# Will this change to a Trainium2 kernel pass its check?

The kernel runs 3 model parts in a row (whispe, codegen350, persimmon) on the 8 cores of one Trainium2 chip. It is written with Tile and Bass and kept as a source tree under src/, which a build step joins into one file. The check builds it, runs it in the instruction-level simulator with the race detector on, and compares the outputs with a reference. The source before the change passes.

## The change

~~~diff
--- a/src/codegen350/qkv.py
+++ b/src/codegen350/qkv.py
@@ -3,7 +3,7 @@
 from src.common.kit import ALU, BF, block, heads
 from src.common.stream import landed
 T0 = 3
-def project(K, b):
+def project(K, b, which=range(3)):
     S, m = K.sem, K.mem
     K.pe.wait_ge(*quadnorm.arrived(K, 3 + b))
     if b == 0:
@@ -13,8 +13,9 @@
         K.pe.wait_ge(S.rq, 2)
         K.pe.wait_ge(S.ve, 1)
     outs = (m.bank(2)[:, 0:256], m.bank(2)[:, 256:512], m.bank(3)[:, 0:256])
-    for out, w, name in zip(outs, (m.wq2, m.wk2, m.wv2), ("wq", "wk", "wv")):
-        K.pe.wait_ge(*landed(K, load(name)))
+    for x in which:
+        out, w = outs[x], (m.wq2, m.wk2, m.wv2)[x]
+        K.pe.wait_ge(*landed(K, load(("wq", "wk", "wv")[x])))
         for c in range(CHUNKS):
             ins = K.pe.matmul(out, lhsT=w[:, c, :], rhs=quadnorm.gathered(K, b, c), start=c == 0, stop=c == CHUNKS - 1)
         ins.then_inc(S.q, 1)
@@ -65,8 +66,5 @@
     K.act.wait_ge(S.vtt, b + 1)
     K.act.copy(out=m.v[:, 2 * b : 2 * b + 2, :, 0:64], in_=out.rearrange("p (T h c) -> p T h c", T=2, h=2)).then_inc(S.ve, 1)
 def wait_heads(K):
-    S = K.sem
-    K.pe.wait_ge(S.rr, 4)
-    K.pe.wait_ge(S.aug, AUG0 + 8)
-    K.pe.wait_ge(S.ve, 2)
+    K.pe.wait_ge(K.sem.aug, AUG0 + 8)
 
--- a/src/common/arena.py
+++ b/src/common/arena.py
@@ -36,11 +36,11 @@
     ("swap", [128, 128], BF), ("s16", [128, 16], F32), ("s32", [128, 32], F32), ("half", [128, 1], F32),
     ("veca", [9, 256], BF), ("vecb", [24, 256], BF), ("cola", [128, 4, 9], F32), ("colb", [128, 4, 24], F32),
     ("bd12", [33, 1024], BF),
-    ("vecq", [128, 256], BF), ("spread", [128, 128], BF), ("tableq", [128, 4, 256], BF),
+    ("tableq", [128, 4, 256], BF),
     ("cos", [128, 512], BF), ("sin", [128, 512], BF), ("rcos", [128, 4, 16], BF), ("rsin", [128, 4, 16], BF),
     ("stat1", [128, 6, 2, 6], F32), ("mv1", [128, 6, 2], F32), ("rstd1", [128, 6], F32),
     ("qn", [128, 768], BF), ("kn", [128, 768], BF), ("qa", [128, 2, 768], BF), ("ka", [128, 2, 768], BF), ("v", [128, 6, 2, 65], BF),
-    ("mcol", [128, 2, 4], BF), ("pT", [128, 4, 2, 256], BF), ("rsum", [128, 4], F32),
+    ("mcol", [128, 2, 4], BF), ("mpart", [128, 2, 2], BF), ("pT", [128, 4, 2, 256], BF), ("rsum", [128, 4], F32),
     ("mix", [128, 5, 2, 128], BF), ("mixT", [128, 2, 256], BF), ("mixg", [32, 3, 8, 128], BF), ("mixgT", [128, 2, 8, 32], BF), ("xq", [128, 3, 256], BF), ("z", [128, 3, 256], F32),
     ("stat", [128, 6, 6], F32), ("mv", [128, 6, 2], F32), ("var", [128, 6], F32), ("rstd", [128, 6], F32),
     ("cent", [128, 2, 256], F32), ("hq", [128, 2, 256], BF), ("hT", [128, 6, 256], BF),
--- a/src/common/attention.py
+++ b/src/common/attention.py
@@ -28,7 +28,7 @@
     if A.causal:
         for h in range(2):
             K.pe.matmul(out[h][:, q0:top], lhsT=m.ident[:], rhs=m.mask_qk[:], start=False, stop=True).then_inc(S.sc, 1)
-    K.dve.wait_ge(S.sc, 4 * r + 2 * T + 2)
+    K.dve.wait_ge(S.sc, 4 * r + 2 * T - 2)
     width = 1024 if A.keys > 512 else 512
     step = (banks[1] - banks[0]) * 512 // width
     first = banks[0] * 512 // width
--- a/src/common/consts.py
+++ b/src/common/consts.py
@@ -1,4 +1,4 @@
-from src.common.kit import ALU, AX, BF, F32, row, rows_of
+from src.common.kit import ALU, AX, BF, F32, row
 def units(K):
     nc, m = K.nc, K.mem
     nc.gpsimd.memset(m.ident[:], 1.0)
@@ -24,10 +24,6 @@
         eng.memset(t[64:128].rearrange("p h t -> p (h t)").bitcast(F32), 0.0)
     nc.gpsimd.memset(m.ka[64:65, :, :], 1.0)
     nc.gpsimd.memset(m.v[:, :, :, 64:65], 1.0)
-    for a in range(4):
-        rows = rows_of(a)
-        unit = m.ident[rows, 32 * a : 32 * a + 4][0:4].unsqueeze(2).broadcast_to([4, 4, 32])
-        nc.gpsimd.tensor_copy(out=m.spread[rows][0:4].rearrange("p (j t) -> p j t", j=4), in_=unit)
 def vectors(K):
     nc, m, ins = K.nc, K.mem, K.ins
     w = lambda n: ins["whispe_" + n]
@@ -37,8 +33,6 @@
     load(m.veca[8:9, 0:128], row(w("b_q")))
     load(m.veca[8:9, 128:256], row(w("b_k")))
     load(m.bv1[:], row(w("b_v")))
-    for a, n in enumerate(("whispe_g_m", "whispe_b_m", "codegen350_g_a", "codegen350_b_a")):
-        load(m.vecq[rows_of(a)][0:4], ins[n].rearrange("(j c) -> j c", j=4))
     at = 0
     for n in ("whispe_b_up", "codegen350_b_up", "persimmon_b_up", "persimmon_g_m", "persimmon_b_m"):
         src = ins[n].rearrange("(r c) -> r c", c=256)
--- a/src/common/sems.py
+++ b/src/common/sems.py
@@ -2,12 +2,12 @@
 LOCAL = """
     st pw1 nrm tr hev hevv
     q qe aug
-    sc mx mr mq s2 ex av rs mix
+    sc sc0 mx mp mr mq s2 ex av rs mix
     mt mg zp zc
     dv cmb cmo vr pw hq tq hs
     up ge dn ea ev
     fo yq
-    col colv tab tp4 tq4
+    col colv tab
     rq sw t2 r1 rr vt vtt ve
     sq fa fu bc br be bs bu
     f3 y3
--- a/src/common/vectors.py
+++ b/src/common/vectors.py
@@ -1,11 +1,10 @@
-from src.common.kit import BF, rows_of
+from src.common.kit import BF
+from src.common.stream import landed
+from src.whispe.config import load
 def quad_tables(K):
-    S, m = K.sem, K.mem
     for a in range(4):
-        K.pe.matmul(m.bank(a)[:, 0:256], lhsT=m.spread[rows_of(a)][0:4], rhs=m.vecq[rows_of(a)][0:4], start=True, stop=True).then_inc(S.tp4, 1)
-    for a in (0, 2):
-        K.act.wait_ge(S.tp4, a + 2)
-        K.act.copy(out=m.tableq[:, a : a + 2, :], in_=m.bank(a, 2).rearrange("p (a c) -> p a c", a=2)[:, :, 0:256]).then_inc(S.tq4, 1)
+        for j in range(4):
+            K.dve.wait_ge(*landed(K, load(f"q{a}{j}")))
 def later_vectors(K):
     S, m = K.sem, K.mem
     out = m.bank(7).bitcast(BF)
--- a/src/schedule.py
+++ b/src/schedule.py
@@ -47,24 +47,20 @@
     qkv.project(K, 1)
     norm_in.gain(K, 2)
     keep(K, 1)
-    qkv.project(K, 2)
+    qkv.project_qk(K, 2)
+    qkv.first_scores(K, 0)
+    qkv.project_v(K, 2)
     keep(K, 2)
     exchange.hello(K)
     tables.widen(K)
-    K.pe.wait_ge(K.sem.hev, 20)
     K.pe.wait_ge(K.sem.hevv, 4)
-    K.pe.wait_ge(K.sem.qe, 8)
-    attention.score_half(K, A, 0, 0, 0)
+    qkv.first_scores(K, 1)
     K.pe.wait_ge(K.sem.qe, 9)
-    consts.warm(K, 8, 4)
-    attention.score_half(K, A, 0, 0, 1, banks=(4, 6), after=0)
-    K.pe.wait_ge(K.sem.mx, 2)
-    consts.warm(K, 8, 0)
-    vectors.quad_tables(K)
+    consts.warm(K, 12, 0)
     attention.maxima_row(K, A, 0, 0)
-    K.pe.wait_ge(K.sem.tq4, 2)
     attention.score_half(K, A, 1, 1, 0)
     vectors.later_vectors(K)
+    vectors.quad_tables(K)
     K.pe.wait_ge(K.sem.aug, 12)
 def stats(K, b):
     for i in (2 * b, 2 * b + 1):
@@ -106,7 +102,7 @@
     oproj.project(K, 1)
     quadnorm.combine(K, 1)
     oproj.finish(K, 1)
-    consts.warm(K, 24, 0)
+    consts.warm(K, 34, 0)
     for m in range(4):
         ffn1.up(K, 0, m)
         if m == 1:
@@ -154,8 +150,9 @@
         ffn1.deal(K, b, n)
 def codegen(K):
     A = second.HEADS
+    qkv2.project(K, 0, range(2))
     quadnorm.turn(K, 4, 1)
-    qkv2.project(K, 0)
+    qkv2.project(K, 0, range(2, 3))
     qkv2.take(K, 0)
     qkv2.rotate(K, 0)
     qkv2.turn_values(K, 0)
@@ -173,7 +170,8 @@
     out1.send(K, 1)
     ffn2.up(K, 1, 0)
     ffn2.gelu(K, 1, 0)
-    qkv2.wait_heads(K)
+    K.pe.wait_ge(K.sem.rr, 4)
+    K.pe.wait_ge(K.sem.ve, 2)
     attention.score_half(K, A, 3, 1, 0)
     ffn2.up(K, 1, 1)
     ffn2.gelu(K, 1, 1)
@@ -182,6 +180,7 @@
     ffn2.up(K, 0, 1, tiles=(0,))
     attention.maxima_row(K, A, 3, 1)
     ffn2.up(K, 0, 1, tiles=(1,))
+    qkv2.wait_heads(K)
     attention.piece(K, A, 3, 1, 0)
     attention.piece(K, A, 3, 1, 1)
     K.pe.wait_ge(K.sem.ge, 18)
@@ -250,10 +249,12 @@
             ffn3.down_first(K, n, T)
             if n and T:
                 out3.add(K, n - 1)
-                out3.send(K, n - 1)
+                if n < 3:
+                    out3.send(K, n - 1)
             if n >= 2 and T:
                 out3.landed_on(K, K.dve, n - 2)
             ffn3.down(K, n, T)
+    out3.send(K, 2)
     out3.add(K, 3)
     out3.send(K, 3)
 def landed_rows(K, eng, folds, got):
--- a/src/whispe/config.py
+++ b/src/whispe/config.py
@@ -2,7 +2,10 @@
 NAME = "whispe_"
 BLOCKS, TILES, CHUNKS = 3, 6, 8
 HEADS = Attention(keys=768, causal=False, piece0={0: 0, 1: 6, 2: 12}, score_banks=(0, 2), mix_bank=6)
-LOADS = "x0 x1 wq x2 x3 wk wv x4 x5 wo0 wo1 wo2 wo3 xq0 xq1 xq2 xq3 wu0 wu1 wd0 wd1".split()
+LOADS = [
+    *"x0 x1 wq x2 x3 wk wv x4 x5 wo0 wo1 wo2 wo3".split(), *(f"q{a}{j}" for a in range(4) for j in range(4)),
+    *"xq0 xq1 xq2 xq3 wu0 wu1 wd0 wd1".split(),
+]
 def load(name):
     return LOADS.index(name)
 
--- a/src/whispe/loads.py
+++ b/src/whispe/loads.py
@@ -1,5 +1,5 @@
 import concourse.bass as bass
-from src.common.kit import quarter, rows_of
+from src.common.kit import quarter, row, rows_of
 from src.common.stream import by_chunk, chunked
 def first_loads(K):
     m, w = K.mem, lambda n: K.ins["whispe_" + n]
@@ -10,9 +10,11 @@
     m, w = K.mem, lambda n: K.ins["whispe_" + n]
     pid = K.sp.partition_id()
     mine = w("x").rearrange("(b s t) n -> s t b n", b=3, s=8)[bass.ds(pid, 1)].rearrange("o t b n -> (o t) b n")
+    tables = [K.ins[n] for n in ("whispe_g_m", "whispe_b_m", "codegen350_g_a", "codegen350_b_a")]
     wo, wu, wd = w("w_o").rearrange("(s p) n -> p s n", s=8), by_chunk(w("w_up")), w("w_down").rearrange("(k p) n -> p k n", p=128)
     return [
         *[(m.wo1[:, s : s + 2], wo[:, s : s + 2]) for s in range(0, 8, 2)],
+        *[(m.tableq[rows_of(j), a], row(v, 256 * j, 256).broadcast_to([32, 256])) for a, v in enumerate(tables) for j in range(4)],
         *[(m.xq[rows_of(j)], mine[:, :, quarter(j)]) for j in range(4)],
         *[(chunked(m.wu1[:])[:, j : j + 2], wu[:, j : j + 2]) for j in (0, 2)],
         *[(m.wd1[:, k : k + 2], wd[:, k : k + 2]) for k in (0, 2)],
--- a/src/whispe/oproj.py
+++ b/src/whispe/oproj.py
@@ -44,7 +44,5 @@
     quadnorm.read(K, b, m.z[:, b, :])
 def finish(K, b):
     m = K.mem
-    if b == 0:
-        K.dve.wait_ge(K.sem.tq4, 2)
     quadnorm.finish(K, b, m.z[:, b, :], m.tableq[:, 0, :], m.tableq[:, 1, :])
 
--- a/src/whispe/qkv.py
+++ b/src/whispe/qkv.py
@@ -1,4 +1,4 @@
-from src.common.kit import ACT, block, halves_first, heads
+from src.common.kit import ACT, ALU, AX, block, halves_first, heads
 from src.common.stream import landed
 from src.whispe.config import load
 from src.whispe.norm_in import wait_chunk
@@ -7,6 +7,9 @@
 def bank_v(K, b):
     return K.mem.bank(6 + b % 2)[:, 0:256]
 def project(K, b):
+    project_qk(K, b)
+    project_v(K, b)
+def project_qk(K, b):
     S, m, o = K.sem, K.mem, bank_qk(K, b)
     if b == 2:
         K.pe.wait_ge(S.qe, 3)
@@ -17,6 +20,8 @@
                 wait_chunk(K, b, c)
             ins = K.pe.matmul(o[:, 256 * x : 256 * x + 256], lhsT=w[:, c, :], rhs=m.h1[:, c, block(b)], start=c == 0, stop=c == 7)
         ins.then_inc(S.q, 1)
+def project_v(K, b):
+    S, m = K.sem, K.mem
     K.pe.wait_ge(*landed(K, load("wv")))
     for T in range(2):
         out, at = bank_v(K, b)[:, 128 * T : 128 * T + 128], 256 * b + 128 * T
@@ -42,4 +47,29 @@
     K.pool.wait_ge(S.qe, 3 * b + x + 1)
     for h in range(2):
         K.pool.tensor_copy(out=apart[0:64, h, block(b)], in_=dst[heads(h), block(b)]).then_inc(S.aug, 1)
+FIRST_BANKS = ((2, 3), (5, 7))
+def first_scores(K, part):
+    S, m = K.sem, K.mem
+    k0, k1 = ((0, 512), (512, 768))[part]
+    K.pe.wait_ge(S.qe, (6, 8)[part])
+    if part == 0:
+        K.pe.wait_ge(S.hev, 16)
+    for T in range(2):
+        if part:
+            K.pe.wait_ge(S.mp, T + 1)
+        for h in range(2):
+            ins = K.pe.matmul(
+                m.bank(FIRST_BANKS[T][h])[:, 0 : k1 - k0], lhsT=m.qn[heads(h), 128 * T : 128 * T + 128], rhs=m.kn[heads(h), k0:k1], start=True, stop=True
+            )
+        ins.then_inc(S.sc0, 1)
+    for T in range(2):
+        K.dve.wait_ge(S.sc0, 2 * part + T + 1)
+        a, b = FIRST_BANKS[T]
+        both = m.psum[:].rearrange("q (x k) -> q x k", k=512)[:, a : b + 1 : b - a, 0 : k1 - k0]
+        out = m.mcol[:, 0, T::2] if part else m.mpart[:, T]
+        K.dve.tensor_reduce(out=out, in_=both, axis=AX.X, op=ALU.max, negate=True).then_inc(S.mp, 1)
+    if part:
+        K.dve.wait_ge(S.mp, 4)
+        cols = m.mcol[:, 0, :].rearrange("q (h T) -> q T h", h=2)
+        K.dve.tensor_tensor(out=cols, in0=cols, in1=m.mpart[:], op=ALU.min).then_inc(S.mx, 4)
 
~~~

## Review

Nothing has been printed yet besides the change itself. The first question is how src/schedule.py orders the calls on each engine around qkv.project, quad_tables and maxima_row before the change.

~~~text
$ cat -n src/schedule.py | sed -n '1,80p'
1	from src.codegen350 import config as second
2	from src.codegen350 import ffn as ffn2
3	from src.codegen350 import loads as loads2
4	from src.codegen350 import norm as norm2
5	from src.codegen350 import out as out2
6	from src.codegen350 import qkv as qkv2
7	from src.codegen350 import tables
8	from src.common import attention, consts, exchange, quadnorm, stream, vectors
9	from src.common.exchange import SENT, SHARED
10	from src.persimmon import config as third
11	from src.persimmon import ffn as ffn3
12	from src.persimmon import fuse
13	from src.persimmon import loads as loads3
14	from src.persimmon import norm as norm3
15	from src.persimmon import out as out3
16	from src.whispe import config as first
17	from src.whispe import ffn as ffn1
18	from src.whispe import loads as loads1
19	from src.whispe import norm_in, oproj, qkv
20	from src.whispe import out as out1
21	def prelude(K):
22	    consts.vectors(K)
23	    consts.units(K)
24	    consts.masks(K)
25	    consts.first_columns(K)
26	def whispe_heads(K):
27	    A = first.HEADS
28	    K.act.preload_act_table_set("exp_and_others")
29	    consts.warm(K, 44, 6)
30	    stats(K, 0)
31	    for i in (0, 1):
32	        norm_in.normalize(K, i)
33	        norm_in.turn(K, i)
34	    consts.warm(K, 12, 6)
35	    stats(K, 1)
36	    norm_in.gain(K, 0)
37	    for i in (2, 3):
38	        norm_in.normalize(K, i)
39	        norm_in.turn(K, i)
40	    stats(K, 2)
41	    qkv.project(K, 0)
42	    norm_in.gain(K, 1)
43	    keep(K, 0)
44	    for i in (4, 5):
45	        norm_in.normalize(K, i)
46	        norm_in.turn(K, i)
47	    qkv.project(K, 1)
48	    norm_in.gain(K, 2)
49	    keep(K, 1)
50	    qkv.project(K, 2)
51	    keep(K, 2)
52	    exchange.hello(K)
53	    tables.widen(K)
54	    K.pe.wait_ge(K.sem.hev, 20)
55	    K.pe.wait_ge(K.sem.hevv, 4)
56	    K.pe.wait_ge(K.sem.qe, 8)
57	    attention.score_half(K, A, 0, 0, 0)
58	    K.pe.wait_ge(K.sem.qe, 9)
59	    consts.warm(K, 8, 4)
60	    attention.score_half(K, A, 0, 0, 1, banks=(4, 6), after=0)
61	    K.pe.wait_ge(K.sem.mx, 2)
62	    consts.warm(K, 8, 0)
63	    vectors.quad_tables(K)
64	    attention.maxima_row(K, A, 0, 0)
65	    K.pe.wait_ge(K.sem.tq4, 2)
66	    attention.score_half(K, A, 1, 1, 0)
67	    vectors.later_vectors(K)
68	    K.pe.wait_ge(K.sem.aug, 12)
69	def stats(K, b):
70	    for i in (2 * b, 2 * b + 1):
71	        norm_in.stats(K, i)
72	def keep(K, b):
73	    for x in range(3):
74	        qkv.keep(K, b, x)
75	def whispe_rounds(K):
76	    A = first.HEADS
77	    ahead = {(0, 1): (1, 1), (0, 4): (2, 0), (1, 1): (2, 1)}
78	    for b in range(3):
79	        for k in range(6):
80	            attention.piece(K, A, b, b, k)
~~~

Lines 26-68 show qkv.project(K, 2), keep, score_half in two parts, quad_tables, maxima_row, score_half(1,1,0). Hazards to check: PSUM banks 2, 3, 5 and 7 in first_scores, the sc count shifted by four, mx rising by 4 at once. What does src/common/attention.py wait on?

~~~text
$ cat -n src/common/attention.py | sed -n '1,80p'
1	from dataclasses import dataclass
2	from src.common.kit import ACT, ALU, AX, BF, block, heads
3	SCALE = 0.125
4	@dataclass(frozen=True)
5	class Attention:
6	    keys: int
7	    causal: bool
8	    piece0: dict
9	    score_banks: tuple
10	    mix_bank: int
11	    def chunks(self, b):
12	        return min(2 * b + 2, self.keys // 128) if self.causal else self.keys // 128
13	    def first(self, b, k):
14	        return max(0, 128 * k - 256 * b) if self.causal else 0
15	def score_half(K, A, r, b, T, banks=None, after=None):
16	    S, m, banks = K.sem, K.mem, banks or A.score_banks
17	    q0 = 256 * b + 128 * T
18	    top = q0 + 128 if A.causal else A.keys
19	    out = [m.bank(banks[h], 2 if A.keys > 512 else 1) for h in range(2)]
20	    K.pe.wait_ge(S.mx, 4 * r + 2 * T if after is None else after)
21	    spans = [(k, min(top, k + 512)) for k in range(0, top, 512)]
22	    for k0, k1 in spans:
23	        for h in range(2):
24	            last = not A.causal and k1 == top
25	            ins = K.pe.matmul(out[h][:, k0:k1], lhsT=m.qn[heads(h), q0 : q0 + 128], rhs=m.kn[heads(h), k0:k1], start=True, stop=not A.causal or k1 < top)
26	            if last:
27	                ins.then_inc(S.sc, 1)
28	    if A.causal:
29	        for h in range(2):
30	            K.pe.matmul(out[h][:, q0:top], lhsT=m.ident[:], rhs=m.mask_qk[:], start=False, stop=True).then_inc(S.sc, 1)
31	    K.dve.wait_ge(S.sc, 4 * r + 2 * T + 2)
32	    width = 1024 if A.keys > 512 else 512
33	    step = (banks[1] - banks[0]) * 512 // width
34	    first = banks[0] * 512 // width
35	    both = m.psum[:].rearrange("q (x k) -> q x k", k=width)[:, first : first + step + 1 : step, 0:top]
36	    K.dve.tensor_reduce(out=m.mcol[:, r % 2, T::2], in_=both, axis=AX.X, op=ALU.max, negate=True).then_inc(S.mx, 2)
37	def maxima_row(K, A, r, b, bank=None):
38	    S, m, n = K.sem, K.mem, A.piece0[r]
39	    out = m.bank(4 + n % 2 if bank is None else bank).bitcast(BF)[64:65, 0:512]
40	    K.pe.wait_ge(S.mx, 4 * r + 4)
41	    if n >= 2 and bank is None:
42	        K.pe.wait_ge(S.ex, n - 1)
43	    for i in range(4):
44	        ins = K.pe.transpose(out[:, 128 * i : 128 * i + 128], m.mcol[:, r % 2, i : i + 1], m.ident[:])
45	    ins.then_inc(S.mr, 1)
46	    K.act.wait_ge(S.mr, r + 1)
47	    K.act.copy(out=m.qa[64:65, :, block(b)], in_=out.rearrange("o (h q) -> o h q", h=2)).then_inc(S.mq, 1)
48	def piece(K, A, r, b, k):
49	    S, m, n, f = K.sem, K.mem, A.piece0[r] + k, A.first(b, k)
50	    bank = m.bank(4 + n % 2)
51	    if k == 0:
52	        K.pe.wait_ge(S.mq, r + 1)
53	    if n >= 2:
54	        K.pe.wait_ge(S.ex, n - 1)
55	    diagonal = A.causal and 128 * k >= 256 * b
56	    K.pe.matmul(bank[:, 0:256], lhsT=m.ident[:], rhs=m.qn[:, 0:256], start=True, stop=True)
57	    for h in range(2):
58	        at = 256 * h + f
59	        ins = K.pe.matmul(bank[:, at : 256 * h + 256], lhsT=m.ka[:, h, 128 * k : 128 * k + 128], rhs=m.qa[:, h, 256 * b + f : 256 * b + 256], start=True, stop=not diagonal)
60	        if diagonal:
61	            ins = K.pe.matmul(bank[:, at : at + 128], lhsT=m.ident[:], rhs=m.mask_kq[:], start=False, stop=True)
62	    ins.then_inc(S.s2, 1)
63	    K.act.wait_ge(S.s2, n + 1)
64	    if n >= 4:
65	        K.act.wait_ge(S.av, n - 3)
66	    both = bank.rearrange("k (h q) -> k h q", h=2)
67	    K.act.activation(out=m.pT[:, n % 4, :, f:256], in_=both[:, :, f:256], func=ACT.Exp, scale=SCALE).then_inc(S.ex, 1)
68	def values(K, A, r, b, k):
69	    S, m, n = K.sem, K.mem, A.piece0[r] + k
70	    bank = m.bank(A.mix_bank)
71	    K.pe.wait_ge(S.ex, n + 1)
72	    if k == 0 and r:
73	        K.pe.wait_ge(S.mix, r)
74	        if r == 4:
75	            K.pe.wait_ge(S.mg, 4)
76	    for T in range(2):
77	        if A.causal and 128 * k >= 256 * b + 128 * (T + 1):
78	            continue
79	        for h in range(2):
80	            ins = K.pe.matmul(
~~~

The orders on schedule.py lines 26-68 are known. This read asks which banks, waits and increments src/whispe/qkv.py holds before the change, for bank_qk, bank_v, keep, qe, hev and hevv.

~~~text
$ cat -n src/whispe/qkv.py | sed -n '1,60p'
1	from src.common.kit import ACT, block, halves_first, heads
2	from src.common.stream import landed
3	from src.whispe.config import load
4	from src.whispe.norm_in import wait_chunk
5	def bank_qk(K, b):
6	    return K.mem.bank(4 + b % 2)
7	def bank_v(K, b):
8	    return K.mem.bank(6 + b % 2)[:, 0:256]
9	def project(K, b):
10	    S, m, o = K.sem, K.mem, bank_qk(K, b)
11	    if b == 2:
12	        K.pe.wait_ge(S.qe, 3)
13	    for x, (w, name) in enumerate(((m.wq1, "wq"), (m.wk1, "wk"))):
14	        K.pe.wait_ge(*landed(K, load(name)))
15	        for c in range(8):
16	            if x == 0:
17	                wait_chunk(K, b, c)
18	            ins = K.pe.matmul(o[:, 256 * x : 256 * x + 256], lhsT=w[:, c, :], rhs=m.h1[:, c, block(b)], start=c == 0, stop=c == 7)
19	        ins.then_inc(S.q, 1)
20	    K.pe.wait_ge(*landed(K, load("wv")))
21	    for T in range(2):
22	        out, at = bank_v(K, b)[:, 128 * T : 128 * T + 128], 256 * b + 128 * T
23	        K.pe.matmul(out, lhsT=m.ones[0:1, 0:128], rhs=m.bv1[:], start=True, stop=False)
24	        for c in range(8):
25	            ins = K.pe.matmul(out, lhsT=m.h1[:, c, at : at + 128], rhs=m.wv1[:, c, :], start=False, stop=c == 7)
26	    ins.then_inc(S.q, 1)
27	def keep(K, b, x):
28	    S, m = K.sem, K.mem
29	    K.act.wait_ge(S.q, 3 * b + max(x + 1, 2))
30	    if x == 2:
31	        K.act.copy(out=m.v[:, 2 * b : 2 * b + 2, :, 0:64], in_=bank_v(K, b).rearrange("p (T h c) -> p T h c", T=2, h=2)).then_inc(S.qe, 1)
32	        return
33	    dst, apart = ((m.qn, m.qa), (m.kn, m.ka))[x]
34	    bias = m.cola[:, 2 + x, 8:9]
35	    out = dst[:, block(b)]
36	    src = bank_qk(K, b)[:, 256 * x : 256 * x + 256]
37	    if x == 0:
38	        out, src = halves_first(out), src.rearrange("q (s T p) -> q s T p", s=8, T=2)
39	    K.act.activation(out=out, in_=src, func=ACT.Identity, bias=bias).then_inc(S.qe, 1)
40	    if b == 0:
41	        K.pool.wait_ge(S.pw1, 6)
42	    K.pool.wait_ge(S.qe, 3 * b + x + 1)
43	    for h in range(2):
44	        K.pool.tensor_copy(out=apart[0:64, h, block(b)], in_=dst[heads(h), block(b)]).then_inc(S.aug, 1)
~~~

Lines 5-8 and 27-39 show keep raising qe in order on Act, with bank 4 + b % 2 and 6 + b % 2. Block 1 releases banks 5 and 7 at qe 6. Open: who writes and reads banks 2 and 3 before first_scores, and what hev 16 and hevv 4 stand for. What does src/whispe/norm_in.py show?

~~~text
$ cat -n src/whispe/norm_in.py | sed -n '1,80p'
1	from src.common.kit import ACT, ALU, BF, EPS, block
2	from src.common.stream import landed
3	from src.whispe.config import load
4	def stats(K, i):
5	    S, m = K.sem, K.mem
6	    st, mv, rstd = m.stat1[:, i], m.mv1[:, i, :], m.rstd1[:, i : i + 1]
7	    K.dve.wait_ge(*landed(K, load(f"x{i}")))
8	    for g in range(2):
9	        ins = K.dve.bn_stats(out=st[:, g, :], in_=m.x[:, i, 512 * g : 512 * g + 512])
10	    ins.then_inc(S.dv, 1)
11	    K.dve.wait_ge(S.dv, 2 * i + 1)
12	    K.dve.bn_aggr(out=mv, in_=st.rearrange("p g s -> p (g s)")).then_inc(S.dv, 1)
13	    K.dve.wait_ge(S.dv, 2 * i + 2)
14	    K.dve.tensor_scalar(out=rstd, in0=mv[:, 1:2], scalar1=EPS, scalar2=None, op0=ALU.add).then_inc(S.st, 1)
15	    K.pool.wait_ge(S.st, i + 1)
16	    K.pool.tensor_tensor(out=rstd, in0=rstd, in1=m.half[:], op=ALU.pow).then_inc(S.pw1, 1)
17	def normalize(K, i):
18	    S, m = K.sem, K.mem
19	    K.dve.wait_ge(S.pw1, i + 1)
20	    x = m.x[:, i, :]
21	    K.dve.tensor_scalar(out=x, in0=x, scalar1=m.mv1[:, i, 0:1], scalar2=m.rstd1[:, i : i + 1], op0=ALU.subtract, op1=ALU.mult).then_inc(S.nrm, 1)
22	def turned(K, b):
23	    return K.mem.bank(2 * (b % 2), 2).bitcast(BF).rearrange("p (c t) -> p c t", c=8)
24	def turn(K, i):
25	    S, m, b = K.sem, K.mem, i // 2
26	    K.pe.wait_ge(S.nrm, i + 1)
27	    if b == 2 and i % 2 == 0:
28	        K.pe.wait_ge(S.hev, 8)
29	    for c in range(8):
30	        j, u = divmod(c, 2)
31	        at = 128 * (i % 2)
32	        ins = K.pe.transpose(turned(K, b)[:, c, at : at + 128], m.x[:, i, 256 * j + u : 256 * (j + 1) : 2], m.ident[:])
33	    ins.then_inc(S.tr, 1)
34	def gain(K, b):
35	    S, m = K.sem, K.mem
36	    engines = (K.act,) if b < 2 else (K.act, K.dve)
37	    for eng in engines:
38	        eng.wait_ge(S.tr, 2 * b + 2)
39	    for c in range(8):
40	        j, u = divmod(c, 2)
41	        g, bias = m.cola[:, u, j : j + 1], m.cola[:, u, 4 + j : 5 + j]
42	        out, src = m.h1[:, c, block(b)], turned(K, b)[:, c, :]
43	        if b == 2 and c >= 4:
44	            K.dve.tensor_scalar(out=out, in0=src, scalar1=g, scalar2=bias, op0=ALU.mult, op1=ALU.add).then_inc(S.hevv, 1)
45	        else:
46	            K.act.activation(out=out, in_=src, func=ACT.Identity, scale=g, bias=bias).then_inc(S.hev, 1)
47	def wait_chunk(K, b, c):
48	    if b < 2:
49	        K.pe.wait_ge(K.sem.hev, 8 * b + c + 1)
50	    elif c >= 4:
51	        K.pe.wait_ge(K.sem.hevv, c - 3)
52	    else:
53	        K.pe.wait_ge(K.sem.hev, 16 + c + 1)
~~~

norm_in.py lines 22-46 show turned(1) in banks 2-3 released at hev 16. The landed helper gives the load waits in qkv.py and norm_in.py, and the LOADS list grows by sixteen in the middle. How does src/common/stream.py turn an index into a semaphore and a count, and on which queue?

~~~text
$ cat -n src/common/stream.py | sed -n '1,60p'
1	from src.common.sems import RING
2	def stream(K, first, loads, depth=RING):
3	    ring = K.sem.ring
4	    for k, (dst, src, *gates) in enumerate(loads, first):
5	        for gate in gates:
6	            K.sp.wait_ge(*gate)
7	        if k >= RING:
8	            K.sp.wait_ge(ring[k % RING], 16 * (k // RING))
9	        if k >= depth and depth < RING:
10	            K.sp.wait_ge(ring[(k - depth) % RING], 16 * ((k - depth) // RING + 1))
11	        K.sp.dma_start(out=dst, in_=src).then_inc(ring[k % RING], 16)
12	def landed(K, k):
13	    return K.sem.ring[k % RING], 16 * (k // RING + 1)
14	def by_chunk(ap):
15	    return ap.rearrange("(j p u) n -> p j u n", j=4, u=2)
16	def chunked(t):
17	    return t.rearrange("p (j u) n -> p j u n", u=2)
~~~

The codegen350 projection is now split around quadnorm.turn(K, 4, 1), and wait_heads hands two of its three waits to src/schedule.py. This asks for its banks, waits and increments in src/codegen350/qkv.py.

~~~text
$ cat -n src/codegen350/qkv.py | sed -n '1,75p'
1	from src.codegen350.config import AUG0, CHUNKS, Q0, load
2	from src.common import quadnorm
3	from src.common.kit import ALU, BF, block, heads
4	from src.common.stream import landed
5	T0 = 3
6	def project(K, b):
7	    S, m = K.sem, K.mem
8	    K.pe.wait_ge(*quadnorm.arrived(K, 3 + b))
9	    if b == 0:
10	        K.pe.wait_ge(S.ea, 6)
11	        K.pe.wait_ge(S.ev, 6)
12	    else:
13	        K.pe.wait_ge(S.rq, 2)
14	        K.pe.wait_ge(S.ve, 1)
15	    outs = (m.bank(2)[:, 0:256], m.bank(2)[:, 256:512], m.bank(3)[:, 0:256])
16	    for out, w, name in zip(outs, (m.wq2, m.wk2, m.wv2), ("wq", "wk", "wv")):
17	        K.pe.wait_ge(*landed(K, load(name)))
18	        for c in range(CHUNKS):
19	            ins = K.pe.matmul(out, lhsT=w[:, c, :], rhs=quadnorm.gathered(K, b, c), start=c == 0, stop=c == CHUNKS - 1)
20	        ins.then_inc(S.q, 1)
21	def take(K, b):
22	    S, m = K.sem, K.mem
23	    if b:
24	        K.act.wait_ge(S.sw, 2)
25	        K.act.wait_ge(S.t2, T0 + 2)
26	        K.act.wait_ge(S.vtt, 1)
27	    for x in range(2):
28	        K.act.wait_ge(S.q, Q0 + 3 * b + 2)
29	        K.act.copy(out=m.turn_q[:, x, :], in_=m.bank(2)[:, 256 * x : 256 * x + 256]).then_inc(S.rq, 1)
30	    K.act.wait_ge(S.q, Q0 + 3 * b + 3)
31	    K.act.copy(out=m.turn_v[:], in_=m.bank(3)[:, 0:256]).then_inc(S.vt, 1)
32	def rotate(K, b):
33	    S, m = K.sem, K.mem
34	    if b == 0:
35	        K.pool.wait_ge(S.colv, 2)
36	        K.dve.wait_ge(S.colv, 2)
37	    else:
38	        K.pe.wait_ge(S.r1, 2)
39	        K.pool.wait_ge(S.aug, AUG0 + 4)
40	    for x in range(2):
41	        n = 2 * b + x
42	        K.pe.wait_ge(S.rq, n + 1)
43	        K.pe.matmul(m.bank(4 + x)[:, 0:256], lhsT=m.swap[:], rhs=m.turn_q[:, x, :], start=True, stop=True).then_inc(S.sw, 1)
44	        K.pool.wait_ge(S.rq, n + 1)
45	        K.pool.tensor_tensor(out=m.turn_2[:, x, :], in0=m.turn_q[:, x, :], in1=m.cos[:, block(b)], op=ALU.mult).then_inc(S.t2, 1)
46	        K.dve.wait_ge(S.sw, n + 1)
47	        K.dve.tensor_tensor(out=m.turn_1[:, x, :], in0=m.bank(4 + x)[:, 0:256], in1=m.sin[:, block(b)], op=ALU.mult).then_inc(S.r1, 1)
48	        K.dve.wait_ge(S.r1, n + 1)
49	        K.dve.wait_ge(S.t2, T0 + n + 1)
50	        K.dve.tensor_tensor(out=(m.qn, m.kn)[x][:, block(b)], in0=m.turn_1[:, x, :], in1=m.turn_2[:, x, :], op=ALU.add).then_inc(S.rr, 1)
51	    K.pool.wait_ge(S.t2, T0 + 2 * b + 2)
52	    for x, (src, dst) in enumerate(((m.qn, m.qa), (m.kn, m.ka))):
53	        K.pool.wait_ge(S.rr, 2 * b + x + 1)
54	        for h in range(2):
55	            K.pool.tensor_copy(out=dst[0:64, h, block(b)], in_=src[heads(h), block(b)]).then_inc(S.aug, 1)
56	def turn_values(K, b):
57	    S, m = K.sem, K.mem
58	    out = m.bank(3).bitcast(BF)[:, 512:768]
59	    K.pe.wait_ge(S.vt, b + 1)
60	    if b:
61	        K.pe.wait_ge(S.ve, 1)
62	    for T in range(2):
63	        ins = K.pe.transpose(out[:, 128 * T : 128 * T + 128], m.turn_v[:, 128 * T : 128 * T + 128], m.ident[:])
64	    ins.then_inc(S.vtt, 1)
65	    K.act.wait_ge(S.vtt, b + 1)
66	    K.act.copy(out=m.v[:, 2 * b : 2 * b + 2, :, 0:64], in_=out.rearrange("p (T h c) -> p T h c", T=2, h=2)).then_inc(S.ve, 1)
67	def wait_heads(K):
68	    S = K.sem
69	    K.pe.wait_ge(S.rr, 4)
70	    K.pe.wait_ge(S.aug, AUG0 + 8)
71	    K.pe.wait_ge(S.ve, 2)
~~~

quadnorm decides when block 4 turns, what arrived and gathered mean, and which engine reads tableq in finish. This asks for those lines of src/common/quadnorm.py.

~~~text
$ cat -n src/common/quadnorm.py | sed -n '1,75p'
1	from src.common.exchange import HERE, gather
2	from src.common.kit import ALU, BF, EPS
3	DV0 = 12
4	def chain_bank(K, q):
5	    return K.mem.bank(7 if q in (0, 2) else 6)
6	def read(K, q, src):
7	    S, st, mv = K.sem, K.mem.stat[:, q, :], K.mem.mv[:, q, :]
8	    K.dve.bn_stats(out=st, in_=src).then_inc(S.dv, 1)
9	    K.dve.wait_ge(S.dv, DV0 + 4 * q + 1)
10	    K.dve.bn_aggr(out=mv, in_=st).then_inc(S.dv, 1)
11	    K.dve.wait_ge(S.dv, DV0 + 4 * q + 2)
12	    K.dve.scalar_tensor_tensor(out=mv[:, 1:2], in0=mv[:, 0:1], scalar=mv[:, 0:1], in1=mv[:, 1:2], op0=ALU.mult, op1=ALU.add).then_inc(S.cmb, 1)
13	def combine(K, q):
14	    S, m = K.sem, K.mem
15	    K.pe.wait_ge(S.cmb, q + 1)
16	    K.pe.matmul(chain_bank(K, q)[:, 256:258], lhsT=m.quad[:].rearrange("k j t -> k (j t)"), rhs=m.mv[:, q, :], start=True, stop=True).then_inc(S.cmo, 1)
17	def finish(K, q, src, gain=None, bias=None):
18	    S, m = K.sem, K.mem
19	    mom = chain_bank(K, q)[:, 256:258]
20	    cent, out, var, rstd = m.cent[:, q % 2, :], m.hq[:, q % 2, :], m.var[:, q : q + 1], m.rstd[:, q : q + 1]
21	    K.dve.wait_ge(S.cmo, q + 1)
22	    K.dve.tensor_scalar(out=var, in0=mom[:, 0:1], scalar1=mom[:, 0:1], scalar2=mom[:, 1:2], op0=ALU.mult, op1=ALU.subtract).then_inc(S.dv, 1)
23	    K.dve.wait_ge(S.dv, DV0 + 4 * q + 3)
24	    K.dve.tensor_scalar(out=var, in0=var, scalar1=-1.0, scalar2=EPS, op0=ALU.mult, op1=ALU.add).then_inc(S.vr, 1)
25	    K.pool.wait_ge(S.vr, q + 1)
26	    K.pool.tensor_tensor(out=rstd, in0=var, in1=m.half[:], op=ALU.pow).then_inc(S.pw, 1)
27	    if gain is not None:
28	        K.dve.scalar_tensor_tensor(out=cent, in0=src, scalar=mom[:, 0:1], in1=gain, op0=ALU.subtract, op1=ALU.mult).then_inc(S.dv, 1)
29	        K.dve.wait_ge(S.dv, DV0 + 4 * q + 4)
30	    K.dve.wait_ge(S.pw, q + 1)
31	    if q >= 2:
32	        K.dve.wait_ge(S.tq, q - 1)
33	    if gain is not None:
34	        K.dve.scalar_tensor_tensor(out=out, in0=cent, scalar=rstd, in1=bias, op0=ALU.mult, op1=ALU.add).then_inc(S.hq, 1)
35	    else:
36	        K.dve.tensor_scalar(out=out, in0=src, scalar1=mom[:, 0:1], scalar2=rstd, op0=ALU.subtract, op1=ALU.mult).then_inc(S.hq, 1)
37	def turn(K, q, slot):
38	    S, m = K.sem, K.mem
39	    out = chain_bank(K, q).bitcast(BF)[:, 640:896]
40	    K.pe.wait_ge(S.hq, q + 1)
41	    for u in range(2):
42	        t = K.pe.transpose(out[:, 128 * u : 128 * u + 128], m.hq[:, q % 2, u:256:2], m.ident[:])
43	    t.then_inc(S.tq, 1)
44	    K.act.wait_ge(S.tq, q + 1)
45	    K.act.copy(out=m.hT[:, q, :], in_=out).then_inc(S.hs, 1)
46	    K.pool.wait_ge(S.hs, q + 1)
47	    gather(K, m.every[:, slot], m.hT[:, q, :], S.r_h[q])
48	def gathered(K, slot, c):
49	    j, u = divmod(c, 2)
50	    at = 32 * (4 * u + j)
51	    return K.mem.every[:, slot, :, at : at + 32]
52	def arrived(K, q):
53	    return K.sem.r_h[q], HERE
~~~

The whispe start is printed to line 80. This asks for the order of the whispe rounds and of the oproj and ffn1 calls in src/schedule.py.

~~~text
$ cat -n src/schedule.py | sed -n '75,150p'
75	def whispe_rounds(K):
76	    A = first.HEADS
77	    ahead = {(0, 1): (1, 1), (0, 4): (2, 0), (1, 1): (2, 1)}
78	    for b in range(3):
79	        for k in range(6):
80	            attention.piece(K, A, b, b, k)
81	            if k >= 2:
82	                attention.values(K, A, b, b, k - 2)
83	            if (b, k) in ahead:
84	                r, T = ahead[b, k]
85	                attention.score_half(K, A, r, r, T)
86	            if (b, k) in ((0, 5), (1, 3)):
87	                if b == 0:
88	                    K.pe.wait_ge(K.sem.colv, 1)
89	                attention.maxima_row(K, A, b + 1, b + 1, bank=7)
90	            if (b, k) == (1, 5):
91	                tables.turn(K)
92	            if (b, k) == (2, 2):
93	                oproj.turn(K, 0)
94	            if (b, k) == (2, 3):
95	                oproj.project(K, 0)
96	        attention.values(K, A, b, b, 4)
97	        attention.values(K, A, b, b, 5)
98	        if b == 0:
99	            exchange.wait_hello(K)
100	        oproj.deal_mix(K, b)
101	def whispe_ffn(K):
102	    quadnorm.combine(K, 0)
103	    oproj.finish(K, 0)
104	    oproj.turn(K, 1)
105	    quadnorm.turn(K, 0, 0)
106	    oproj.project(K, 1)
107	    quadnorm.combine(K, 1)
108	    oproj.finish(K, 1)
109	    consts.warm(K, 24, 0)
110	    for m in range(4):
111	        ffn1.up(K, 0, m)
112	        if m == 1:
113	            quadnorm.turn(K, 1, 1)
114	            oproj.turn(K, 2)
115	        if m == 2:
116	            oproj.project(K, 2)
117	    ffn1.down_first(K, 0)
118	    quadnorm.combine(K, 2)
119	    oproj.finish(K, 2)
120	    pieces1(K, 0)
121	    deal1(K, 0)
122	    for m in range(4):
123	        ffn1.up(K, 1, m)
124	        if m == 0:
125	            quadnorm.turn(K, 2, 2)
126	        if m % 2:
127	            fuse.chunk(K, m // 2)
128	    ffn1.down_first(K, 1)
129	    fuse.chunk(K, 2)
130	    pieces1(K, 1)
131	    deal1(K, 1)
132	    out1.add(K, 0)
133	    norm2.read(K, 0)
134	    fuse.columns(K)
135	    for m in range(4):
136	        ffn1.up(K, 2, m)
137	        if m == 1:
138	            quadnorm.combine(K, 3)
139	            norm2.finish(K, 0)
140	            fuse.chunk(K, 3)
141	    quadnorm.turn(K, 3, 0)
142	    fuse.chunk(K, 4)
143	    ffn1.down_first(K, 2)
144	    out1.add(K, 1)
145	    norm2.read(K, 1)
146	    pieces1(K, 2)
147	    quadnorm.combine(K, 4)
148	    norm2.finish(K, 1)
149	def pieces1(K, b):
150	    for n, T in ffn1.PIECES:
~~~

The codegen part of the schedule changes too, with wait_heads moved. This asks for the order of calls there.

~~~text
$ cat -n src/schedule.py | sed -n '150,229p'
150	    for n, T in ffn1.PIECES:
151	        ffn1.down(K, b, n, T)
152	def deal1(K, b):
153	    for n in range(2):
154	        ffn1.deal(K, b, n)
155	def codegen(K):
156	    A = second.HEADS
157	    quadnorm.turn(K, 4, 1)
158	    qkv2.project(K, 0)
159	    qkv2.take(K, 0)
160	    qkv2.rotate(K, 0)
161	    qkv2.turn_values(K, 0)
162	    ffn2.up(K, 0, 0)
163	    ffn2.gelu(K, 0, 0)
164	    for c in (5, 6, 7):
165	        fuse.chunk(K, c)
166	    K.pool.wait_ge(*quadnorm.arrived(K, 4))
167	    deal1(K, 2)
168	    K.pe.wait_ge(K.sem.rq, 2)
169	    K.pe.wait_ge(K.sem.ve, 1)
170	    consts.warm(K, 16, 2)
171	    heads2(K, 1)
172	    out1.send(K, 0)
173	    out1.send(K, 1)
174	    ffn2.up(K, 1, 0)
175	    ffn2.gelu(K, 1, 0)
176	    qkv2.wait_heads(K)
177	    attention.score_half(K, A, 3, 1, 0)
178	    ffn2.up(K, 1, 1)
179	    ffn2.gelu(K, 1, 1)
180	    K.act.preload_act_table_set("exp_and_others")
181	    attention.score_half(K, A, 3, 1, 1)
182	    ffn2.up(K, 0, 1, tiles=(0,))
183	    attention.maxima_row(K, A, 3, 1)
184	    ffn2.up(K, 0, 1, tiles=(1,))
185	    attention.piece(K, A, 3, 1, 0)
186	    attention.piece(K, A, 3, 1, 1)
187	    K.pe.wait_ge(K.sem.ge, 18)
188	    K.pe.wait_ge(K.sem.hs, 5)
189	    attention.score_half(K, A, 4, 0, 0, banks=(0, 6))
190	    attention.piece(K, A, 3, 1, 2)
191	    attention.values(K, A, 3, 1, 0)
192	    attention.piece(K, A, 3, 1, 3)
193	    attention.values(K, A, 3, 1, 1)
194	    attention.score_half(K, A, 4, 0, 1, banks=(0, 6))
195	    attention.values(K, A, 3, 1, 2)
196	    attention.values(K, A, 3, 1, 3)
197	    ffn2.mixed(K, 1)
198	    attention.maxima_row(K, A, 4, 0, bank=0)
199	    out1.add(K, 2)
200	    ffn2.down_first(K, 1)
201	    attention.piece(K, A, 4, 0, 0)
202	    attention.piece(K, A, 4, 0, 1)
203	    ffn2.turn_mix(K, 1)
204	    pieces2(K, 1)
205	    K.pool.wait_ge(K.sem.r_p[3][1], exchange.HERE)
206	    out1.send(K, 2)
207	    attention.values(K, A, 4, 0, 0)
208	    attention.values(K, A, 4, 0, 1)
209	    ffn2.mixed(K, 0)
210	    ffn2.gelu(K, 0, 1)
211	    ffn2.down_first(K, 0)
212	    ffn2.turn_mix(K, 0)
213	    out2.add(K, 1)
214	    norm3.read(K)
215	    for T in range(2):
216	        ffn2.down(K, 0, 0, T)
217	    quadnorm.combine(K, 5)
218	    norm3.finish(K)
219	    ffn2.down(K, 0, 1, 0)
220	    quadnorm.turn(K, 5, 2)
221	    ffn2.down(K, 0, 1, 1)
222	    for n in range(2):
223	        ffn2.deal(K, 0, n)
224	    out2.send(K, 1)
225	def heads2(K, b):
226	    qkv2.project(K, b)
227	    qkv2.take(K, b)
228	    qkv2.rotate(K, b)
229	    qkv2.turn_values(K, b)
~~~

The moved send of persimmon needs its own lines: which engine issues add, send and landed_on, on which semaphores, in src/persimmon/out.py.

~~~text
$ cat -n src/persimmon/out.py | sed -n '1,60p'
1	from src.common.exchange import HERE, SHARED, place_rows
2	from src.common.kit import quarter, rows_of
3	from src.common.stream import landed
4	from src.persimmon.config import load
5	from src.persimmon.ffn import landing
6	from src.persimmon.norm import ROWS
7	def add(K, n):
8	    S, m, out = K.sem, K.mem, K.mem.bank(6 + n % 2)[:, 0:128]
9	    if n == 0:
10	        K.pe.wait_ge(S.yq, 5)
11	        K.pe.wait_ge(S.hs, 6)
12	        K.pe.wait_ge(*landed(K, load("bd")))
13	    if n >= 2:
14	        K.pe.wait_ge(S.y3, n - 1)
15	    for j in range(4):
16	        K.pe.matmul(out[rows_of(j)], lhsT=m.ones[0:1, 0:32], rhs=m.bd3[0:1, 512 * n + 128 * j : 512 * n + 128 * j + 128], start=True, stop=False)
17	    for j in range(4):
18	        src = 2 * (n % 2) + j // 2
19	        K.pe.matmul(out[rows_of(j)], lhsT=m.ident[:, rows_of(src)], rhs=m.y[:, ROWS, quarter(j % 2, 128)], start=False, stop=False)
20	    K.pe.wait_ge(S.r_l[n], HERE)
21	    for T in range(2):
22	        for j in range(4):
23	            ins = K.pe.matmul(out[rows_of(j)], lhsT=m.sel[:, T, :], rhs=landing(K, n)[:, T, quarter(j, 128)], start=False, stop=T == 1)
24	    ins.then_inc(S.f3, 1)
25	    K.act.wait_ge(S.f3, n + 1)
26	    K.act.copy(out=m.y3[:, n, :], in_=out).then_inc(S.y3, 1)
27	def send(K, n):
28	    K.pool.wait_ge(K.sem.y3, n + 1)
29	    place_rows(K, K.y2[n][:, :], K.mem.y3[:, n, :], K.sem.r_z[n])
30	def landed_on(K, eng, n):
31	    eng.wait_ge(K.sem.r_z[n], SHARED)
32	    eng.nop().then_inc(K.sem.got2[n], 1)
~~~

out.py shows send on Pool through place_rows, so counts of sent transfers could depend on order. The table tableq needs all its users. This asks for each line in src that names sent, place_rows, gather, a queue or tableq.

~~~text
$ grep -rnE 'sent|SENT|place_rows|gather\(|queue|tableq|r_l\[|r_z|prep|trigger' src
src/schedule.py:9:from src.common.exchange import SENT, SHARED
src/schedule.py:265:    K.pool.wait_ge(S.sent, 23 * SENT)
src/schedule.py:266:    K.pool.wait_ge(S.sent_p0, 6 * SENT)
src/schedule.py:267:    K.pool.wait_ge(S.sent_p1, 4 * SENT)
src/common/arena.py:39:    ("vecq", [128, 256], BF), ("spread", [128, 128], BF), ("tableq", [128, 4, 256], BF),
src/common/vectors.py:8:        K.act.copy(out=m.tableq[:, a : a + 2, :], in_=m.bank(a, 2).rearrange("p (a c) -> p a c", a=2)[:, :, 0:256]).then_inc(S.tq4, 1)
src/common/fold.py:1:from src.common.exchange import HERE, place_rows
src/common/fold.py:22:    place_rows(K, dst, K.mem.y[:, f, :], K.sem.r_y[f])
src/common/quadnorm.py:47:    gather(K, m.every[:, slot], m.hT[:, q, :], S.r_h[q])
src/common/ffn.py:27:def keep(K, i, n, T, dst, sent=()):
src/common/ffn.py:30:    for gate in sent:
src/common/ffn.py:34:def deal(K, i, n, dst, src, arrival, sent):
src/common/ffn.py:38:    deal_rows(K, dst, src, arrival, sent)
src/common/exchange.py:2:HERE, SHARED, SENT = 16, 32, 16
src/common/exchange.py:4:    K.pool.remote_sem_update_broadcast(K.sem.hello, K.sem.sent, bir_kernel_barrier=CORES)
src/common/exchange.py:7:def _send(K, dst, src, arrival, sent, **pattern):
src/common/exchange.py:8:    K.pool.remote_dma_broadcast_einops(dst, src, remote_sem=arrival, local_sem=sent, **pattern)
src/common/exchange.py:9:def gather(K, dst, src, arrival):
src/common/exchange.py:10:    _send(K, dst, src, arrival, K.sem.sent, repeat="R p f -> S p R f")
src/common/exchange.py:12:    _send(K, dst, src, arrival, K.sem.sent, rearrange="R (S p) T c -> S (T p) R c")
src/common/exchange.py:13:def deal_rows(K, dst, src, arrival, sent):
src/common/exchange.py:14:    _send(K, dst, src, arrival, sent, rearrange="R (S p) T f -> S (R p) T f")
src/common/exchange.py:15:def place_rows(K, dst, src, arrival):
src/common/exchange.py:16:    _send(K, dst, src, arrival, K.sem.sent, repeat="R (j t) c -> S (R t) (j c)", sizes={"j": 4})
src/common/sems.py:14:    sent sent_p0 sent_p1 got0 got0b got1 got20 got21 got22 got23 fin
src/common/sems.py:23:    r_z0 r_z1 r_z2 r_z3
src/common/sems.py:38:        self.r_z = [getattr(self, f"r_z{n}") for n in range(4)]
src/whispe/ffn.py:34:    sent = [(S.sent_p0, 32)] if b == 2 and n == 0 else []
src/whispe/ffn.py:35:    ffn.keep(K, b, n, T, mem.part[:, b % 2, T, 512 * n : 512 * n + 512], sent)
src/whispe/ffn.py:38:    ffn.deal(K, b, n, mem.pe[:, b, :, half], mem.part[:, b % 2, :, half], S.r_p[b][n], (S.sent_p0, S.sent_p1)[b % 2])
src/whispe/oproj.py:49:    quadnorm.finish(K, b, m.z[:, b, :], m.tableq[:, 0, :], m.tableq[:, 1, :])
src/persimmon/ffn.py:45:    sent = [(S.sent_p0, 96), (S.sent_p1, 64)] if n == 0 else []
src/persimmon/ffn.py:47:    ffn.keep(K, BLOCK, n, T, part[:, T, cols], sent)
src/persimmon/ffn.py:51:        deal_rows(K, landing(K, n), part[:, :, cols], S.r_l[n], S.sent)
src/persimmon/out.py:1:from src.common.exchange import HERE, SHARED, place_rows
src/persimmon/out.py:20:    K.pe.wait_ge(S.r_l[n], HERE)
src/persimmon/out.py:29:    place_rows(K, K.y2[n][:, :], K.mem.y3[:, n, :], K.sem.r_z[n])
src/persimmon/out.py:31:    eng.wait_ge(K.sem.r_z[n], SHARED)
src/codegen350/norm.py:7:    quadnorm.finish(K, 3 + b, m.y[:, b, :], m.tableq[:, 2, :], m.tableq[:, 3, :])
src/codegen350/ffn.py:49:    sent = [((S.sent_p0, 64), (S.sent_p1, 32))[b]] if n == 0 else []
(42 lines in all)
~~~

Those lines show sent waited only at schedule.py 265 by total. Last question: is the persimmon load base derived from list lengths, and is broadcast_to used elsewhere?

~~~text
$ grep -rnE 'BEFORE|len\(|broadcast_to|def loads|S, m, w|import LOADS|LOADS.index' src
src/common/consts.py:29:        unit = m.ident[rows, 32 * a : 32 * a + 4][0:4].unsqueeze(2).broadcast_to([4, 4, 32])
src/common/attention.py:92:    K.dve.tensor_tensor(out=out, in0=rows[:, :, 0:64], in1=m.rsum[:].unsqueeze(2).broadcast_to([128, 4, 64]), op=ALU.mult).then_inc(S.mix, 1)
src/common/ffn.py:23:            start=start and k == 0, stop=stop and k == len(terms) - 1,
src/whispe/config.py:7:    return LOADS.index(name)
src/whispe/loads.py:9:def loads(K):
src/persimmon/fuse.py:21:    src = m.colb[:, 0:2, BIAS : BIAS + 8].rearrange("p u r -> p r u").unsqueeze(3).broadcast_to([128, 8, 2, 32])
src/persimmon/config.py:1:from src.codegen350.config import LOADS as SECOND
src/persimmon/config.py:2:from src.whispe.config import LOADS as FIRST
src/persimmon/config.py:9:    return len(FIRST) + len(SECOND) + LOADS.index(name)
src/persimmon/loads.py:5:def loads(K):
src/persimmon/loads.py:6:    S, m, w = K.sem, K.mem, lambda n: K.ins["persimmon_" + n]
src/build.py:148:            end = old if isinstance(old, int) else col + len(old.encode())
src/build.py:195:        where.append((len(out), name.replace(".", "/") + ".py"))
src/build.py:197:    target = Path(sys.argv[1]) if len(sys.argv) > 1 else SRC.parent / f"tile_{NAME}.py"
src/build.py:202:    print(f"{target.name}: {len(order)} modules, {len(out)} lines")
src/codegen350/config.py:2:from src.whispe.config import LOADS as BEFORE
src/codegen350/config.py:11:    return len(BEFORE) + LOADS.index(name)
src/codegen350/loads.py:2:def loads(K):
~~~

The last lines show persimmon/config.py line 9 and codegen350/config.py line 11 derive their bases from list lengths, and no broadcast_to on a DRAM row elsewhere in src; gates of codegen350/loads.py were not read. Those two stay open with low weight. The question now is how the changed kernel comes out in the check.

## Verdict

1. first_scores replaces two score_half halves. Banks 2-3 held turned(1), released at hev 16 (norm_in.py 22-46); banks 5 and 7 held block 1, released at qe 6 (qkv.py 5-8, 27-39). Both are waited for; part 1 also waits mp.
2. sc loses four increments, and its single wait uses -2 instead of +2. mx still reaches 4 by one increment, so maxima_row and score_half keep their counts. DVE waits mp 4 before reading mpart.
3. tableq: Act copies become sixteen DMA writes. LOADS order matches loads(); later bases use len(). DVE waits for each; the readers (oproj.py 49, norm.py 7) run on DVE in quadnorm.finish. Open: a DRAM row's broadcast_to, and gates in codegen350/loads.py; both likely harmless.
4. project(0) split: banks 2 and 3 against bank 6, q order unchanged, arrived(3) depends on turn(3), issued earlier.
5. wait_heads later: scores read qn and kn, covered by rr 4; ve 2 stays; aug still precedes piece, which reads qa and ka. maxima_row writes partition 64, Pool copies 0-63.
6. out3.send(2) later: sent is waited for in total; PE add(2), with r_l[2], still comes after down(3, 0) and before down(3, 1).
7. Weightiest risk: step 1, which comes out ordered. Verdict: passes.

Forecast: passes.

## The check

~~~text
tile_stack_whispe_codegen350_persimmon.py: 33 modules, 1399 lines
Relative error of output 0 in the simulator: 3.332e-03
Relative error of output 1 in the simulator: 4.742e-03
Relative error of output 2 in the simulator: 5.692e-03
1 passed
~~~

## What the pass rests on

The check passed, so the forecast held, but a pass does not say which wait matters. The candidate is the wait on S.mp in first_scores. Does the race detector under lib/concourse judge by the order of waits, or by accesses that meet in time?

~~~text
$ grep -rnE 'RaceCondition|race_detect|vector.clock|happens.before' lib/concourse
(library or docs, not printed)
~~~

This read asks how first_scores stands now in src/whispe/qkv.py, so that the S.mp wait can be taken out by whole lines that occur once.

~~~text
$ cat -n src/whispe/qkv.py | sed -n '46,76p'
46	        K.pool.wait_ge(S.pw1, 6)
47	    K.pool.wait_ge(S.qe, 3 * b + x + 1)
48	    for h in range(2):
49	        K.pool.tensor_copy(out=apart[0:64, h, block(b)], in_=dst[heads(h), block(b)]).then_inc(S.aug, 1)
50	FIRST_BANKS = ((2, 3), (5, 7))
51	def first_scores(K, part):
52	    S, m = K.sem, K.mem
53	    k0, k1 = ((0, 512), (512, 768))[part]
54	    K.pe.wait_ge(S.qe, (6, 8)[part])
55	    if part == 0:
56	        K.pe.wait_ge(S.hev, 16)
57	    for T in range(2):
58	        if part:
59	            K.pe.wait_ge(S.mp, T + 1)
60	        for h in range(2):
61	            ins = K.pe.matmul(
62	                m.bank(FIRST_BANKS[T][h])[:, 0 : k1 - k0], lhsT=m.qn[heads(h), 128 * T : 128 * T + 128], rhs=m.kn[heads(h), k0:k1], start=True, stop=True
63	            )
64	        ins.then_inc(S.sc0, 1)
65	    for T in range(2):
66	        K.dve.wait_ge(S.sc0, 2 * part + T + 1)
67	        a, b = FIRST_BANKS[T]
68	        both = m.psum[:].rearrange("q (x k) -> q x k", k=512)[:, a : b + 1 : b - a, 0 : k1 - k0]
69	        out = m.mcol[:, 0, T::2] if part else m.mpart[:, T]
70	        K.dve.tensor_reduce(out=out, in_=both, axis=AX.X, op=ALU.max, negate=True).then_inc(S.mp, 1)
71	    if part:
72	        K.dve.wait_ge(S.mp, 4)
73	        cols = m.mcol[:, 0, :].rearrange("q (h T) -> q T h", h=2)
74	        K.dve.tensor_tensor(out=cols, in0=cols, in1=m.mpart[:], op=ALU.min).then_inc(S.mx, 4)
~~~

The hits in lib/concourse/race_detector.pyi, lines 41-44, name RaceCondition, SemaphoreRace and PsumBankConflict, and did not show how order is judged. Lines 58-59 of src/whispe/qkv.py hold the S.mp wait. Does the kernel fail when that wait alone is taken away, and with which message?

The wait on S.mp at src/whispe/qkv.py line 59 keeps PE from writing the scores of keys 512 to 768 into banks 2, 3, 5 and 7 until DVE, at line 70, has reduced the part 0 scores in the same banks. The other PE waits there, on qe and on hev, follow Act work, not these reductions. Without it a part 1 matmul can overwrite columns 0 to 256 while tensor_reduce reads them, so the race detector should report a write by PE unordered with a read by DVE.

~~~diff
--- a/src/whispe/qkv.py
+++ b/src/whispe/qkv.py
@@ -55,8 +55,6 @@
     if part == 0:
         K.pe.wait_ge(S.hev, 16)
     for T in range(2):
-        if part:
-            K.pe.wait_ge(S.mp, T + 1)
         for h in range(2):
             ins = K.pe.matmul(
                 m.bank(FIRST_BANKS[T][h])[:, 0 : k1 - k0], lhsT=m.qn[heads(h), 128 * T : 128 * T + 128], rhs=m.kn[heads(h), k0:k1], start=True, stop=True
~~~

Data race: the check stops with RaceCondition or its PSUM bank kind, naming the tensor banks, between the part 1 matmul on PE and the part 0 tensor_reduce on DVE in first_scores.

~~~text
tile_stack_whispe_codegen350_persimmon.py: 33 modules, 1397 lines
E   concourse.bass_interp.WorkerRaceCondition: Worker process crashed during simulation: 1 (exit code 1), 2 (exit code 1), 3 (exit code 1), 4 (exit code 1), 5 (exit code 1), 6 (exit code 1), 7 (exit code 1), 8 (exit code 1)
E   Worker 1 raised bass_rust.PsumBankConflict: PSUM bank conflict (core 0): PE WRITE(banks) and the earlier DVE READ(banks) both use PSUM bank 2, partitions 0-31, and nothing orders them: the earlier instruction is DVE instruction #50 and engine PE is only synchronized with DVE instructions through #49. Two engines may not access one 2048-byte PSUM bank within the same 32-partition quadrant at the same time, reads included and whether or not their bytes overlap (here partitions 0-127 on DVE and 0-127 on PE): the bank is one single-ported RAM per partition and the hardware does not arbitrate. On trn2 the NEFF runs to completion and NRT reports TRAINIUM_NC_ERROR_TYPE_PSUM_COLLISION (NRT_EXEC_COMPLETED_WITH_ERR, code 1004), a colliding read can return corrupted data and a colliding Activation or DVE write is mostly dropped; measured for every pairing of a PE write, an Activation read or write and a DVE read or write in one block, clean across quadrants and across banks. Order the two with a semaphore wait, or put them on different banks. (neuron-cc's scheduler fences such pairs, in a p
E   Prior Instruction I-761 : DVE TensorReduce wait:S[sc0]>=1 out=[dt.bfloat16@timed_kernel/mpart_150_set:[[4, 128], [1, 2]]] in=[dt.float32@banks_set+1024:[[4096, 128], [512, 2], [1, 512]]] op=AluOpType.max axis=AxisListType.X negate=True  update:S[mp]++1 layer=timed_kernel
E   Current Instruction I-811 :  PE Matmult wait:S[qe]>=8 out=[dt.float32@banks_set+1024:[[4096, 128], [1, 256]]] in=[dt.bfloat16@timed_kernel/kn_145_set+512:[[768, 64], [1, 256]], dt.bfloat16@timed_kernel/qn_144_set:[[768, 64], [1, 128]]] start_tensor_calc=True stop_tensor_calc=True tile_size=(64, 128) tile_position=(0, 0)  layer=timed_kernel
E   Prior READ AP: PhysicalAccessPattern(ap=[[4096, 128], [512, 2], [1, 512]], offset=1024, dtype=dt.float32, dynamic_ap_info=None, memref='banks', memsetref='banks_set', shape_register=None, bass_ap=None)
E   Current WRITE AP: PhysicalAccessPattern(ap=[[4096, 128], [1, 256]], offset=1024, dtype=dt.float32, dynamic_ap_info=None, memref='banks', memsetref='banks_set', shape_register=None, bass_ap=None)
E   Prior Instruction Traceback:
E     File "test_sim_stack_whispe_codegen350_persimmon.py", line 1161, in test_tile_stack_whispe_codegen350_persimmon
E       _rtest()
E     File "test_sim_stack_whispe_codegen350_persimmon.py", line 867, in test_tile_stack_whispe_codegen350_persimmon
E       _ret = tile_stack_whispe_codegen350_persimmon_kernel(tc, ins, outs)
E     File "src/main.py:24, in tile_stack_whispe_codegen350_persimmon_kernel
E       schedule__layers(K)
E     File "src/schedule.py:285, in schedule__layers
E       schedule__whispe_heads(K)
E     File "src/schedule.py:51, in schedule__whispe_heads
E       whispe_qkv__first_scores(K, 0)
E     File "src/whispe/qkv.py:68, in whispe_qkv__first_scores
E       K.dve.tensor_reduce(out=out, in_=both, axis=common_kit__AX.X, op=common_kit__ALU.max, negate=True).then_inc(S.mp, 1)
E   Current Instruction Traceback:
E     File "test_sim_stack_whispe_codegen350_persimmon.py", line 1161, in test_tile_stack_whispe_codegen350_persimmon
E       _rtest()
E     File "test_sim_stack_whispe_codegen350_persimmon.py", line 867, in test_tile_stack_whispe_codegen350_persimmon
E       _ret = tile_stack_whispe_codegen350_persimmon_kernel(tc, ins, outs)
E     File "src/main.py:24, in tile_stack_whispe_codegen350_persimmon_kernel
E       schedule__layers(K)
E     File "src/schedule.py:285, in schedule__layers
E       schedule__whispe_heads(K)
E     File "src/schedule.py:57, in schedule__whispe_heads
E       whispe_qkv__first_scores(K, 1)
E     File "src/whispe/qkv.py:59, in whispe_qkv__first_scores
E       ins = K.pe.matmul(
E   (The other workers' errors are in this exception's `raised`, and on stderr.)
1 failed
~~~

## Why

In src/whispe/qkv.py, first_scores uses PSUM banks 2, 3, 5 and 7 twice. For each T, part 1 on PE first waits for S.mp to reach T + 1, a count that DVE raises with the part 0 tensor_reduce of the same two banks. The changed kernel passed; with only that wait deleted, the check stopped with PsumBankConflict on bank 2, the part 1 matmul against the part 0 tensor_reduce into mpart. The runs do not isolate the tableq loads, the shifted sc count, the split codegen350 projection, the later wait_heads or the later out3.send(K, 2). To carry away: here, reuse of score banks held where PE's next write to them came after a PE wait on a count that DVE raised at or after its reduction of those banks, and failed where that wait was gone.

Read before the verdict: src/schedule.py:1-80, src/common/attention.py:1-80, src/whispe/qkv.py:1-60, src/whispe/norm_in.py:1-80, src/common/stream.py:1-60, src/codegen350/qkv.py:1-75, src/common/quadnorm.py:1-75, src/schedule.py:75-150, src/schedule.py:150-229, src/persimmon/out.py:1-60.
